# Will this change to a Trainium2 kernel pass its check?

The kernel runs 3 model parts in a row (ditxl, bertb, codegen350) on the 8 cores of one Trainium2 chip. It is written with Tile and Bass and kept as a source tree under src/, which a build step joins into one file. The check builds it, runs it in the instruction-level simulator with the race detector on, and compares the outputs with a reference. The source before the change passes.

## The change

~~~diff
--- a/src/bertb/layer.py
+++ b/src/bertb/layer.py
@@ -25,7 +25,7 @@
     prep.turn(c, c.pool, 0, c.s.ct_pool)
     prep.twice(c)
     qkv.pe(c)
-    warm(c, 8, c.a["bw_qkv"][:, 0, 0, 0:512])
+    warm(c, 8, c.a["bw_qkv"][:, 0, 0, 0:512], bank=0)
     steps(c, PE, {"S": attn.scores_pe, "T": attn.turn_pe, "X": attn.mix_pe})
     proj.pe(c)
     mlp.up_pe(c)
--- a/src/bertb/loads.py
+++ b/src/bertb/loads.py
@@ -12,7 +12,7 @@
     w = {n: c.x[f"bertb_w_{n}"][:, :].rearrange("(k p) c -> p k c", p=128) for n in ("q", "k", "v", "o", "up")}
     c.sp.wait_ge(c.s.m_pe, 3)
     issue_parts(c, AT, "up", PARTS["up"], c.a["bw_up"][:], w["up"])
-    c.sp.wait_ge(c.s.q_pe, 10)
+    c.sp.wait_ge(c.s.n_pe, 6)
     c.sp.wait_ge(c.s.rx_h2c, PER_SEND)
     for i, n in enumerate("qkv"):
         issue_parts(c, AT, n, PARTS[n], c.a["bw_qkv"][:, i, :, :], w[n])
--- a/src/common/blocks.py
+++ b/src/common/blocks.py
@@ -16,7 +16,7 @@
         for m, out in enumerate(outs):
             last = nc.tensor.matmul(out, lhsT(m, k), rhs(m, k), start=k == 0 and m == 0, stop=k == n_k - 1, skip_group_check=True)
     return last
-def warm(c, n, rhs, bank=0):
+def warm(c, n, rhs, bank):
     for _ in range(n):
         c.pe.matmul(c.a.bank(bank)[:, 0 : rhs.shape[-1]], c.a["id_b"][:], rhs, start=True, stop=True)
 def preload(c, func):
--- a/src/ditxl/attn.py
+++ b/src/ditxl/attn.py
@@ -2,14 +2,14 @@
 from src.common import exchange, softmax
 from src.common.blocks import transposes
 from src.ditxl.config import CHUNK, E, MY_T
+from src.ditxl.plan import BANKS
 ALU = mybir.AluOpType
 def two_banks(c, n):
-    return c.a.bank(2 * (n % 2), 2).rearrange("p (c s) -> p c s", c=2)[:, :, 0:CHUNK]
+    return c.a.bank(BANKS["scores"][n % 2], 2).rearrange("p (c s) -> p c s", c=2)[:, :, 0:CHUNK]
 def scores_pe(c, n):
     h, t = divmod(n, 6)
-    if t == 0:
-        c.pe.wait_ge(c.s.q_act, 2 + 2 * h)
-        c.pe.wait_ge(c.s.q_dve, 2 + 2 * h)
+    if n == 0:
+        c.pe.wait_ge(c.s.r_dve, 12)
     if n >= 2:
         c.pe.wait_ge(c.s.s_exp, n - 1)
     for i in (0, 1):
@@ -25,30 +25,36 @@
         c.act.wait_ge(c.s.t_pe, n - 3)
     out = c.a["dp"][:, n % 4, :].rearrange("p (c s) -> p c s", c=2)
     softmax.exp(c.nc, out, two_banks(c, n), c.a["dnmax"][:, n : n + 1]).then_inc(c.s.s_exp, 1)
+def turned(c, n):
+    return c.a.bank16(BANKS["turned"][n % 2])[:, 0:768]
 def turn_pe(c, n):
     c.pe.wait_ge(c.s.s_exp, n + 1)
     if n >= 2:
-        c.pe.wait_ge(c.s.t_ev, n - 1)
+        c.pe.wait_ge(*((c.s.t_act, n // 3) if n % 3 == 1 else (c.s.t_dve, n - 1 - (n - 1) // 3)))
     p = c.a["dp"][:, n % 4, :]
-    transposes(c.nc, c.a.bank16(4 + n % 2)[:, 0:768], [p[:, 128 * s : 128 * s + 128] for s in range(6)], c.a["id_b"]).then_inc(c.s.t_pe, 1)
-def turn_dve(c, n):
+    transposes(c.nc, turned(c, n), [p[:, 128 * s : 128 * s + 128] for s in range(6)], c.a["id_b"]).then_inc(c.s.t_pe, 1)
+def turn_out(c, n):
     h, t = divmod(n, 6)
-    c.dve.wait_ge(c.s.t_pe, n + 1)
-    src = c.a.bank16(4 + n % 2)[:, 0:768].rearrange("p (s t) -> p s t", s=6)
-    c.dve.tensor_copy(c.a["dpT"][:, h, :, 128 * t : 128 * t + 128], src).then_inc(c.s.t_ev, 1)
+    on_act = n % 3 == 2
+    (c.act if on_act else c.dve).wait_ge(c.s.t_pe, n + 1)
+    out, src = c.a["dpT"][:, h, :, 128 * t : 128 * t + 128], turned(c, n).rearrange("p (s t) -> p s t", s=6)
+    (c.act.copy if on_act else c.dve.tensor_copy)(out, src).then_inc(c.s.t_act if on_act else c.s.t_dve, 1)
 def mix_bank(c, half):
-    return c.a.bank(6 + half)[0:MY_T, 0 : 4 * (E + 1)].rearrange("p (j e) -> p j e", j=4)
+    return c.a.bank(BANKS["mix"][half])[0:MY_T, 0 : 4 * (E + 1)].rearrange("p (j e) -> p j e", j=4)
 def mix_pe(c, h):
-    c.pe.wait_ge(c.s.t_ev, 6 * h + 6)
+    c.pe.wait_ge(c.s.t_dve, 4 * h + 4)
+    c.pe.wait_ge(c.s.t_act, 2 * h + 2)
     c.pe.wait_ge(c.s.q_pool, 7)
     for half in (0, 1):
         if h == 1:
             c.pe.wait_ge(c.s.v_dve, half + 1)
+        elif half == 1:
+            c.pe.wait_ge(c.s.m_dve, 4)
         for j in range(4):
             at = MY_T * (4 * half + j)
             m = min(128, 768 - at)
             for s in range(6):
-                out = c.a.bank(6 + half)[0:m, (E + 1) * j : (E + 1) * (j + 1)]
+                out = c.a.bank(BANKS["mix"][half])[0:m, (E + 1) * j : (E + 1) * (j + 1)]
                 last = c.pe.matmul(out, c.a["dpT"][:, h, s, at : at + m], c.a["dv"][:, s, h, :], start=s == 0, stop=s == 5)
         last.then_inc(c.s.v_pe, 1)
 def mix_dve(c, h):
--- a/src/ditxl/gates.py
+++ b/src/ditxl/gates.py
@@ -1,23 +1,25 @@
 from src.ditxl.config import CHUNK, MY_T
+from src.ditxl.plan import BANKS
+FILLS = BANKS["gates"]
 GATES = ((18, "dgate2"), (45, "dgate5"))
 def dve(c):
     c.dve.drain()
     c.dve.tensor_copy(c.a["dmod_b"][:], c.a["dmod"][:]).then_inc(c.s.m_dve, 1)
-def pe(c, banks):
+def pe(c):
     c.pe.wait_ge(c.s.m_dve, 6)
     c.pe.wait_ge(c.s.v_dve, 4)
     for f in range(6):
-        if f >= len(banks):
-            c.pe.wait_ge(c.s.g_act, f + 1 - len(banks))
-        ps = c.a.bank(banks[f % len(banks)])
+        if f >= len(FILLS):
+            c.pe.wait_ge(c.s.g_act, f + 1 - len(FILLS))
+        ps = c.a.bank(FILLS[f % len(FILLS)])
         for i in range(3):
             k = GATES[f // 3][0] + 3 * (f % 3) + i
             column = c.a["dmod_b"][:, k : k + 1].to_broadcast([128, MY_T])
             last = c.pe.matmul(ps[0:MY_T, 128 * i : 128 * i + 128], column, c.a["id_b"][:], start=True, stop=True)
         last.then_inc(c.s.g_pe, 1)
-def act(c, banks):
+def act(c):
     for f in range(6):
         c.act.wait_ge(c.s.g_pe, f + 1)
         out = c.a[GATES[f // 3][1]][:, CHUNK * (f % 3) : CHUNK * (f % 3) + CHUNK]
-        c.act.copy(out, c.a.bank(banks[f % len(banks)])[0:MY_T, 0:CHUNK]).then_inc(c.s.g_act, 1)
+        c.act.copy(out, c.a.bank(FILLS[f % len(FILLS)])[0:MY_T, 0:CHUNK]).then_inc(c.s.g_act, 1)
 
--- a/src/ditxl/layer.py
+++ b/src/ditxl/layer.py
@@ -5,12 +5,13 @@
 from src.bertb import loads as bertb
 from src.codegen350 import loads as codegen350
 from src.ditxl import attn, gates, ln1, loads, mlp, mod, proj, qkv
+from src.ditxl.plan import BANKS
 AF = mybir.ActivationFunctionType
 SENDS = 10
 MLP_PE, MLP_DVE = "D0 D1 D2 U0 U1 W U2", "D0 D1 D2 U0 U1 U2"
-ATTN_PE = "Q0 Q1 S0 S1 Q2 T0 S2 Q3 T1 S3 T2 S4 M T3 S5 V0 T4 S6 V1 T5 S7 V2 T6 S8 V3 T7 S9 V4 T8 S10 V5 T9 S11 X0 T10 T11 X1"
-ATTN_ACT = "Q0 E0 Q2 E1 E2 E3 E4 E5 V0 E6 V1 E7 V2 E8 V3 E9 V4 E10 V5 E11"
-ATTN_DVE = "Q1 S0 S1 T0 S2 Q3 T1 S3 T2 S4 M T3 S5 T4 S6 T5 S7 T6 S8 T7 S9 T8 S10 T9 S11 X0 T10 T11 X1 N"
+ATTN_PE = "N0 N1 R0 N2 N3 R1 N4 N5 R2 S0 S1 T0 S2 T1 S3 M T2 S4 T3 S5 T4 S6 T5 S7 T6 S8 X0 T7 S9 T8 S10 T9 S11 T10 T11 X1"
+ATTN_ACT = "N0 N1 N2 N3 N4 N5 E0 E1 E2 E3 T2 E4 E5 E6 T5 E7 E8 E9 T8 E10 E11 T11"
+ATTN_DVE = "R0 R1 R2 S0 S1 T0 S2 T1 S3 M S4 T3 S5 T4 S6 S7 T6 S8 X0 T7 S9 S10 T9 S11 T10 X1 N"
 def run(c):
     loads.first(c)
     bertb.early(c)
@@ -26,8 +27,8 @@
     mod.first_send(c)
     for n in range(1, 6):
         ln1.tile_pool(c, n)
+    qkv.value_pool(c)
     mod.second_send(c)
-    qkv.value_pool(c)
     attn.mix_send(c, 0)
     attn.mix_send(c, 1)
     mlp.pad(c)
@@ -41,9 +42,9 @@
     mod.pack_pe(c)
     ln1.columns_pe(c)
     qkv.warm_pe(c)
-    steps(c, ATTN_PE, {"Q": qkv.pair_pe, "V": qkv.value_pe, "S": attn.scores_pe, "T": attn.turn_pe, "M": mod.second_pe, "X": attn.mix_pe})
-    warm(c, 8, c.a["dw_qkv"][:, 0, :, :].rearrange("p w e -> p (w e)"))
-    gates.pe(c, (6, 7, 0))
+    steps(c, ATTN_PE, {"N": qkv.rows_pe, "R": qkv.turn_pe, "S": attn.scores_pe, "T": attn.turn_pe, "M": mod.second_pe, "X": attn.mix_pe})
+    warm(c, 8, c.a["dw_qkv"][:, 0, :, :].rearrange("p w e -> p (w e)"), BANKS["wait"])
+    gates.pe(c)
     proj.pe(c)
     mlp.up_pe(c)
     steps(c, MLP_PE, {"D": mlp.down_pe, "U": mlp.sum_pe, "W": mlp.wait_pe})
@@ -53,8 +54,8 @@
     for n in range(6):
         ln1.tile_act(c, n)
     ln1.columns_out(c, (2, 5, 8), True)
-    steps(c, ATTN_ACT, {"Q": qkv.pair_out, "V": qkv.value_out, "E": attn.exp_act})
-    gates.act(c, (6, 7, 0))
+    steps(c, ATTN_ACT, {"N": qkv.rows_act, "E": attn.exp_act, "T": attn.turn_out})
+    gates.act(c)
     proj.act(c)
     preload(c, AF.Gelu_apprx_tanh)
     mlp.up_act(c)
@@ -69,7 +70,7 @@
         ln1.tile_dve(c, n)
     mod.total(c, 0, 18, "dmod_all", c.s.rx_mod)
     ln1.columns_out(c, (0, 1, 3, 4, 6, 7), False)
-    table = {"Q": qkv.pair_out, "S": attn.max_dve, "T": attn.turn_dve, "M": mod.second_dve, "X": attn.mix_dve}
+    table = {"R": qkv.turn_dve, "S": attn.max_dve, "T": attn.turn_out, "M": mod.second_dve, "X": attn.mix_dve}
     table["N"] = lambda c: mod.total(c, 18, 54, "dmod_all2", c.s.rx_mod2)
     steps(c, ATTN_DVE, table)
     gates.dve(c)
--- a/src/ditxl/ln1.py
+++ b/src/ditxl/ln1.py
@@ -4,9 +4,9 @@
 from src.common.stream import landed
 from src.ditxl.config import EPS, KT
 from src.ditxl.loads import AT
+from src.ditxl.plan import BANKS
 ALU, AF = mybir.AluOpType, mybir.ActivationFunctionType
 ORDER = (3, 4, 5, 0, 1, 2)
-BANKS = (2, 3, 4, 5, 6, 7)
 FILLS = KT
 def tile_dve(c, n):
     i = ORDER[n]
@@ -31,7 +31,7 @@
                 c.pe.wait_ge(c.s.l_act, 3 * half + 3)
             if g == 2 * f and f >= 6:
                 c.pe.wait_ge(*((c.s.l_evd, f - 5) if f < 8 else (c.s.l_eva, 1)))
-            ps = c.a.bank16(BANKS[f % 6])[:, 512 * (g % 2) : 512 * (g % 2) + 384]
+            ps = c.a.bank16(BANKS["columns"][f % 6])[:, 512 * (g % 2) : 512 * (g % 2) + 384]
             first = 0 if half else 3
             last = transposes(c.nc, ps, [c.a["dx"][:, first + i, 128 * k : 128 * k + 128] for i in range(3)], c.a["id_b"])
         last.then_inc(c.s.l_pe, 1)
@@ -42,7 +42,7 @@
         engine.wait_ge(c.s.l_pe, f + 1)
         for g in (2 * f, 2 * f + 1):
             half, k = divmod(g, KT)
-            src = c.a.bank16(BANKS[f % 6])[:, 512 * (g % 2) : 512 * (g % 2) + 384].rearrange("p (o i) -> p o i", o=8)
+            src = c.a.bank16(BANKS["columns"][f % 6])[:, 512 * (g % 2) : 512 * (g % 2) + 384].rearrange("p (o i) -> p o i", o=8)
             out = c.a["dhT"][:, k, :].rearrange("p (o h i) -> p o h i", o=8, h=2)[:, :, half, :]
             gain, bias = c.a["dmod"][:, 9 + k : 10 + k], c.a["dmod"][:, k : k + 1]
             if on_act:
--- a/src/ditxl/mlp.py
+++ b/src/ditxl/mlp.py
@@ -5,9 +5,9 @@
 from src.common.stream import landed, names
 from src.ditxl.config import CHUNK, COL_UP, D, HT, KT, MY_T, T
 from src.ditxl.loads import AT
+from src.ditxl.plan import BANKS
 ALU, AF = mybir.AluOpType, mybir.ActivationFunctionType
-DOWN = (4, 5, 6, 7, 0, 1)
-SUM = (2, 3, 2)
+DOWN, SUM = BANKS["down"], BANKS["sum"]
 ORDER = (2, 0, 1)
 def at(n):
     return slice(CHUNK * n, CHUNK * n + CHUNK)
@@ -16,12 +16,12 @@
     def product(n, k):
         m, half = divmod(n, 2)
         w = c.a["dw_up"][:, k, 128 * m : 128 * m + HT[m]]
-        return c.pe.matmul(c.a.bank(n % 8)[0 : HT[m], 0:CHUNK], w, h2[:, 4 * half : 4 * half + 4, k, :], start=k == 0, stop=k == KT - 1)
+        return c.pe.matmul(c.a.bank(BANKS["up"][n % 8])[0 : HT[m], 0:CHUNK], w, h2[:, 4 * half : 4 * half + 4, k, :], start=k == 0, stop=k == KT - 1)
     for n in names("w_up", 3):
         c.pe.wait_ge(*landed(c, AT[n]))
     c.pe.wait_ge(c.s.p_dve, 7)
     c.pe.wait_ge(c.s.p_act, 2)
-    warm(c, 20, c.a["dw_up"][:, 0, 0:512])
+    warm(c, 20, c.a["dw_up"][:, 0, 0:512], BANKS["wait"])
     for piece, rx in enumerate((c.s.rx_h2a, c.s.rx_h2b, c.s.rx_h2c)):
         c.pe.wait_ge(rx, exchange.PER_SEND)
         if piece < 2:
@@ -38,7 +38,7 @@
     for n in range(10):
         m, half = divmod(n, 2)
         c.act.wait_ge(c.s.u_pe, n + 1)
-        ps = c.a.bank(n % 8)[0 : HT[m], 0:CHUNK].rearrange("p (r c t) -> p r c t", r=4, c=6)
+        ps = c.a.bank(BANKS["up"][n % 8])[0 : HT[m], 0:CHUNK].rearrange("p (r c t) -> p r c t", r=4, c=6)
         out = c.a["dhidT"][0 : HT[m], m, :].rearrange("p (c r t) -> p r c t", c=6, r=8)[:, 4 * half : 4 * half + 4]
         bias = c.a["cols"][0 : HT[m], COL_UP + m : COL_UP + m + 1]
         c.act.activation(out, ps, AF.Gelu_apprx_tanh, bias=bias).then_inc(c.s.u_act, 1)
@@ -81,7 +81,7 @@
 def wait_pe(c):
     c.pe.wait_ge(c.s.d_dve, 9)
     c.pe.wait_ge(c.s.d_act, 9)
-    warm(c, 4, c.a["dw_down"][:, 0, 0:512], bank=DOWN[0])
+    warm(c, 6, c.a["dw_down"][:, 0, 0:512], bank=DOWN[0])
 def sum_pe(c, i):
     if i == 2:
         c.pe.wait_ge(c.s.f_dve, 1)
--- a/src/ditxl/mod.py
+++ b/src/ditxl/mod.py
@@ -3,8 +3,9 @@
 from src.common.blocks import transposes
 from src.common.stream import landed
 from src.bertb.config import COL_Q as BERT_Q, SCALE as BERT_SCALE
-from src.ditxl.config import COL_MOD, COL_Q, SCALE
+from src.ditxl.config import COL_MOD
 from src.ditxl.loads import AT, ROWS
+from src.ditxl.plan import BANKS
 ALU, AF, X = mybir.AluOpType, mybir.ActivationFunctionType, mybir.AxisListType
 PARTS = ((slice(0, 128), slice(0, 1)), (slice(0, 16), slice(1, 2)))
 def silu_act(c):
@@ -32,27 +33,27 @@
     c.pe.wait_ge(c.s.m_dve, 1)
     c.pe.wait_ge(*landed(c, AT["mod"]))
     c.pe.wait_ge(*landed(c, AT["mod16"]))
-    part(c, 0, 18, 0)
+    part(c, 0, 18, BANKS["mod"])
 def pack_pe(c):
     for n in ROWS:
         c.pe.wait_ge(*landed(c, AT[n]))
     c.pe.wait_ge(c.s.const, 2)
-    transposes(c.nc, c.a.bank16(1)[:, 0:128], [c.a["rows"][:]], c.a["id_b"]).then_inc(c.s.m_pe, 1)
+    transposes(c.nc, c.a.bank16(BANKS["pack"])[:, 0:128], [c.a["rows"][:]], c.a["id_b"]).then_inc(c.s.m_pe, 1)
 def first_act(c):
     c.act.wait_ge(c.s.m_pe, 1)
-    c.act.copy(c.a["dmod_part"][:, 0:18], c.a.bank(0)[:, 0:18]).then_inc(c.s.m_act, 1)
+    c.act.copy(c.a["dmod_part"][:, 0:18], c.a.bank(BANKS["mod"])[:, 0:18]).then_inc(c.s.m_act, 1)
 def first_send(c):
     c.pool.wait_ge(c.s.m_act, 3)
     exchange.gather(c, c.a["dmod_all"][:], c.a["dmod_part"][:, 0:18], c.s.rx_mod)
 def pack_dve(c):
     cols = c.a["cols"]
     c.dve.wait_ge(c.s.m_pe, 2)
-    c.dve.tensor_copy(cols[:], c.a.bank16(1)[:, 0:128])
+    c.dve.tensor_copy(cols[:], c.a.bank16(BANKS["pack"])[:, 0:128])
     c.dve.drain()
     c.dve.tensor_scalar(cols[:, BERT_Q : BERT_Q + 6], cols[:, BERT_Q : BERT_Q + 6], BERT_SCALE, None, op0=ALU.mult)
     for at in (COL_MOD + 9, COL_MOD + 36):
-        c.dve.tensor_scalar(cols[:, at : at + 9], cols[:, at : at + 9], 1.0, None, op0=ALU.add)
-    c.dve.tensor_scalar(c.a["dbq"][:], cols[0:72, COL_Q : COL_Q + 2], SCALE, None, op0=ALU.mult).then_inc(c.s.m_dve, 1)
+        last = c.dve.tensor_scalar(cols[:, at : at + 9], cols[:, at : at + 9], 1.0, None, op0=ALU.add)
+    last.then_inc(c.s.m_dve, 1)
 def total(c, lo, hi, name, rx):
     a, v = c.a, c.dve
     v.wait_ge(rx, exchange.PER_SEND)
@@ -62,11 +63,11 @@
 def second_pe(c):
     c.pe.wait_ge(*landed(c, AT["mod_b"]))
     c.pe.wait_ge(*landed(c, AT["mod16_b"]))
-    c.pe.wait_ge(c.s.q_dve, 4)
-    part(c, 18, 54, 7)
+    c.pe.wait_ge(c.s.n_act, 12)
+    part(c, 18, 54, BANKS["mod2"])
 def second_dve(c):
     c.dve.wait_ge(c.s.m_pe, 3)
-    c.dve.tensor_copy(c.a["dmod_part"][:, 18:54], c.a.bank(7)[:, 18:54]).then_inc(c.s.m_dve, 1)
+    c.dve.tensor_copy(c.a["dmod_part"][:, 18:54], c.a.bank(BANKS["mod2"])[:, 18:54]).then_inc(c.s.m_dve, 1)
 def second_send(c):
     c.pool.wait_ge(c.s.m_dve, 4)
     exchange.gather(c, c.a["dmod_all2"][:], c.a["dmod_part"][:, 18:54], c.s.rx_mod2)
--- a/src/ditxl/plan.py
+++ b/src/ditxl/plan.py
@@ -7,7 +7,7 @@
     "r4": [[("dw_o", (128, KT, D), BF)], [("drecv", (MY_T, 8, D), BF)]],
     "r5": [[("dw_up", (128, KT, HID), BF), ("dw_down", (128, 5, D), BF)]],
     "r6": [
-        [("dqk", (72, 2, 2, T), BF), ("dv", (128, 6, 2, E + 1), BF), ("dpT", (128, 2, 6, T), BF), ("dp", (128, 4, T), BF)],
+        [("dqk_rows", (128, 6, 2 * MY_E), BF), ("dqk", (72, 2, 2, T), BF), ("dv", (128, 6, 2, E + 1), BF), ("dpT", (128, 2, 6, T), BF), ("dp", (128, 4, T), BF)],
         [("dh2_all", (128, 8, KT * MY_T), BF), ("dhidT", (128, 5, T), BF), ("dsend", (128, 6, D), BF)],
     ],
     "kt": [[("dgap", (128, 2304), BF),
@@ -16,7 +16,7 @@
         ("dy", (MY_T, D), BF),
         ("dcond", (128, 2), BF), ("dtanh", (128, 2), F32), ("dsilu", (128, 2), BF),
         ("dmod_part", (128, 54), F32), ("dmod_all", (128, 8, 18), F32), ("dmod_all2", (128, 8, 36), F32), ("dmod", (128, 54), F32), ("dmod_b", (128, 54), BF),
-        ("dst", (128, 6, 18), F32), ("dmv", (128, 6, 2), F32), ("drstd", (128, 6), F32), ("dnb", (128, 6), F32), ("dbq", (72, 2), F32),
+        ("dst", (128, 6, 18), F32), ("dmv", (128, 6, 2), F32), ("drstd", (128, 6), F32), ("dnb", (128, 6), F32),
         ("dnmax", (128, 12), F32), ("drinv", (MY_T, 16), F32), ("dbv", (128, MY_E), BF),
         ("dx_own", (MY_T, D), BF), ("dbo", (1, D), BF), ("dbd", (MY_T, D), BF),
         ("dxn2", (MY_T, D), BF), ("dmix", (MY_T, 8, MY_E), BF), ("dmix_all", (MY_T, 8, MY_E), BF),
@@ -24,4 +24,11 @@
         ("dtmp", (MY_T, CHUNK), F32),
     ]],
 }
+BANKS = {
+    "mod": 0, "pack": 1, "columns": (2, 3, 4, 5, 6, 7),
+    "rows": (6, 7), "turned": (4, 5), "scores": (0, 2), "mod2": 7, "mix": (6, 7), "gates": (6, 7, 0),
+    "mixT": (4, 5), "proj": (1, 2, 3), "pieces": (6, 7, 4),
+    "up": (0, 1, 2, 3, 4, 5, 6, 7), "down": (4, 5, 6, 7, 0, 1), "sum": (2, 3, 2),
+    "wait": 0,
+}
 
--- a/src/ditxl/proj.py
+++ b/src/ditxl/proj.py
@@ -4,22 +4,23 @@
 from src.common.stream import landed, names
 from src.ditxl.config import CHUNK, EPS, KT, MY_T
 from src.ditxl.loads import AT
+from src.ditxl.plan import BANKS
 ALU, AF = mybir.AluOpType, mybir.ActivationFunctionType
 HALVES = (range(0, 5), range(5, KT))
-PIECES = (6, 7, 4)
 def at(n):
     return slice(CHUNK * n, CHUNK * n + CHUNK)
 def tile(k):
     return slice(MY_T * k, MY_T * k + MY_T)
-def turned(c, bank, ks):
-    return c.a.bank16(bank)[:, 0 : MY_T * len(ks)]
+def turned(c, i, ks):
+    return c.a.bank16(BANKS["mixT"][i])[:, 0 : MY_T * len(ks)]
 def pe(c):
     a, s = c.a, c.s
     mix = a["dmix_all"][:].rearrange("p r f -> p (r f)")
     c.pe.wait_ge(s.rx_mix, 2 * exchange.PER_SEND)
-    c.pe.wait_ge(s.t_ev, 12)
+    c.pe.wait_ge(s.t_dve, 8)
+    c.pe.wait_ge(s.t_act, 4)
     for i, ks in enumerate(HALVES):
-        transposes(c.nc, turned(c, 4 + i, ks), [mix[:, 128 * k : 128 * k + 128] for k in ks], a["id_b"]).then_inc(s.p_pe, 1)
+        transposes(c.nc, turned(c, i, ks), [mix[:, 128 * k : 128 * k + 128] for k in ks], a["id_b"]).then_inc(s.p_pe, 1)
     c.pe.wait_ge(s.s_exp, 12)
     for n in (*names("wo", 3), "bo"):
         c.pe.wait_ge(*landed(c, AT[n]))
@@ -27,9 +28,9 @@
         for k in range(KT):
             if n == 0 and k in (0, 5):
                 c.pe.wait_ge(s.p_act if k else s.p_dve, 1)
-            c.pe.matmul(a.bank(1 + n)[0:MY_T, 0:CHUNK], a["dmixT"][:, tile(k)], a["dw_o"][:, k, at(n)], start=k == 0, stop=False)
+            c.pe.matmul(a.bank(BANKS["proj"][n])[0:MY_T, 0:CHUNK], a["dmixT"][:, tile(k)], a["dw_o"][:, k, at(n)], start=k == 0, stop=False)
         bias = a["dbo"][:, at(n)]
-        c.pe.matmul(a.bank(1 + n)[0:MY_T, 0:CHUNK], a["ones_b"][0:1, 0:MY_T], bias, start=False, stop=True).then_inc(s.p_pe, 1)
+        c.pe.matmul(a.bank(BANKS["proj"][n])[0:MY_T, 0:CHUNK], a["ones_b"][0:1, 0:MY_T], bias, start=False, stop=True).then_inc(s.p_pe, 1)
     c.pe.wait_ge(s.g_act, 6)
     for n in range(3):
         c.pe.wait_ge(s.p_dve, 3 + n)
@@ -38,7 +39,7 @@
             last = transposes(c.nc, piece_bank(c, n)[:, tile(i)], [t], a["perm"])
         last.then_inc(s.p_pe, 1)
 def piece_bank(c, n):
-    return c.a.bank16(PIECES[n])[:, 0 : 3 * MY_T]
+    return c.a.bank16(BANKS["pieces"][n])[:, 0 : 3 * MY_T]
 def piece_out(c, n):
     a = c.a
     (c.act if n == 1 else c.dve).wait_ge(c.s.p_pe, 6 + n)
@@ -56,14 +57,14 @@
 def dve(c):
     a, s, v = c.a, c.s, c.dve
     v.wait_ge(s.p_pe, 1)
-    v.tensor_copy(a["dmixT"][:, 0 : 5 * MY_T], turned(c, 4, HALVES[0])).then_inc(s.p_dve, 1)
+    v.tensor_copy(a["dmixT"][:, 0 : 5 * MY_T], turned(c, 0, HALVES[0])).then_inc(s.p_dve, 1)
     v.wait_ge(s.g_act, 3)
     for n in ("own1", "own0"):
         v.wait_ge(*landed(c, AT[n]))
     st, mv = a["dst"][0:MY_T, 0, :], a["dmv"][0:MY_T, 0, :]
     for n in range(3):
         v.wait_ge(s.p_pe, 3 + n)
-        v.tensor_tensor(a["dtmp"][:], a.bank(1 + n)[0:MY_T, 0:CHUNK], a["dgate2"][:, at(n)], ALU.mult)
+        v.tensor_tensor(a["dtmp"][:], a.bank(BANKS["proj"][n])[0:MY_T, 0:CHUNK], a["dgate2"][:, at(n)], ALU.mult)
         v.drain()
         v.tensor_tensor(a["dx1"][:, at(n)], a["dtmp"][:], a["dx_own"][:, at(n)], ALU.add)
         v.drain()
@@ -78,7 +79,7 @@
 def act(c):
     a, s = c.a, c.s
     c.act.wait_ge(s.p_pe, 2)
-    c.act.copy(a["dmixT"][:, 5 * MY_T :], turned(c, 5, HALVES[1])).then_inc(s.p_act, 1)
+    c.act.copy(a["dmixT"][:, 5 * MY_T :], turned(c, 1, HALVES[1])).then_inc(s.p_act, 1)
     piece_out(c, 1)
 def send(c):
     for n, (sem, count, rx) in enumerate(((c.s.p_dve, 6, c.s.rx_h2a), (c.s.p_act, 2, c.s.rx_h2b), (c.s.p_dve, 7, c.s.rx_h2c))):
--- a/src/ditxl/qkv.py
+++ b/src/ditxl/qkv.py
@@ -1,64 +1,63 @@
 from concourse import mybir
-from src.common.blocks import warm
+from src.common.blocks import transposes, warm
 from src.common.stream import landed
-from src.ditxl.config import CHUNK, COL_K, E, KT, MY_E, SCALE
+from src.ditxl.config import COL_K, COL_Q, E, KT, MY_E, SCALE
 from src.ditxl.loads import AT
-ALU, AF = mybir.AluOpType, mybir.ActivationFunctionType
-PAIRS = (6, 4, 6, 6)
+from src.ditxl.plan import BANKS
+ALU = mybir.AluOpType
 def ones(c):
     c.pool.memset(c.a["dv"][:, :, :, E : E + 1], 1.0).then_inc(c.s.q_pool, 1)
 def warm_pe(c):
-    c.pe.wait_ge(c.s.m_dve, 2)
     c.pe.wait_ge(c.s.m_act, 3)
     for n in ("wq", "wk", "wv"):
         c.pe.wait_ge(*landed(c, AT[n]))
-    warm(c, 8, c.a["dw_qkv"][:, 0, :, :].rearrange("p w e -> p (w e)"))
-def pair_pe(c, n):
-    h, which = divmod(n, 2)
-    if n == 0:
+    warm(c, 8, c.a["dw_qkv"][:, 0, :, :].rearrange("p w e -> p (w e)"), BANKS["wait"])
+def rows_bank(c, t):
+    return c.a.bank(BANKS["rows"][t % 2])[:, 0 : 3 * MY_E]
+def rows_pe(c, t):
+    if t == 0:
         c.pe.wait_ge(c.s.l_evd, 6)
         c.pe.wait_ge(c.s.l_eva, 3)
-    if n < 2:
-        c.pe.wait_ge(*landed(c, AT["wk" if which else "wq"]))
-    else:
-        c.pe.wait_ge(c.s.q_act, 2 * n - 2)
+    if t >= 2:
+        c.pe.wait_ge(c.s.n_act, 2 * t - 2)
     for k in range(KT):
-        for i in (0, 1):
-            ps = c.a.bank(PAIRS[n] + i)[0:E, 0:CHUNK]
-            w = c.a["dw_qkv"][:, k, which, E * h : E * h + E]
-            last = c.pe.matmul(ps, w, c.a["dhT"][:, k, CHUNK * i : CHUNK * i + CHUNK], start=k == 0, stop=k == KT - 1)
-    last.then_inc(c.s.q_pe, 1)
-def pair_out(c, n):
-    h, which = divmod(n, 2)
-    (c.dve if which else c.act).wait_ge(c.s.q_pe, n + 1)
-    if which == 0:
-        c.act.wait_ge(c.s.m_dve, 2)
-    for i in (0, 1):
-        ps, out = c.a.bank(PAIRS[n] + i)[0:E, 0:CHUNK], c.a["dqk"][:, which, h, CHUNK * i : CHUNK * i + CHUNK]
-        if which:
-            c.dve.tensor_scalar(out, ps, c.a["cols"][0:E, COL_K + h : COL_K + h + 1], None, op0=ALU.add).then_inc(c.s.q_dve, 1)
-        else:
-            c.act.activation(out, ps, AF.Identity, bias=c.a["dbq"][:, h : h + 1], scale=SCALE).then_inc(c.s.q_act, 1)
-def value_pe(c, t):
-    if t == 0:
-        c.pe.wait_ge(*landed(c, AT["wv"]))
-    if t == 0:
-        c.pe.wait_ge(c.s.q_dve, 4)
-    elif t == 1:
-        c.pe.wait_ge(c.s.m_dve, 4)
-    else:
-        c.pe.wait_ge(c.s.q_act, 3 + t)
-    ps = c.a.bank(6 + t % 2)[:, 0:MY_E]
-    for k in range(KT):
-        last = c.pe.matmul(ps, c.a["dhT"][:, k, 128 * t : 128 * t + 128], c.a["dw_qkv"][:, k, 2, :], start=k == 0, stop=k == KT - 1)
-    last.then_inc(c.s.q_pe, 1)
-def value_out(c, t):
-    c.act.wait_ge(c.s.q_pe, 5 + t)
-    c.act.copy(c.a["dv"][:, t, :, 0:E], c.a.bank(6 + t % 2)[:, 0:MY_E].rearrange("p (h e) -> p h e", h=2)).then_inc(c.s.q_act, 1)
+        w = c.a["dw_qkv"][:, k, :, :].rearrange("p w e -> p (w e)")
+        last = c.pe.matmul(rows_bank(c, t), c.a["dhT"][:, k, 128 * t : 128 * t + 128], w, start=k == 0, stop=k == KT - 1)
+    last.then_inc(c.s.n_pe, 1)
+def rows_act(c, t):
+    c.act.wait_ge(c.s.n_pe, t + 1)
+    ps = rows_bank(c, t)
+    c.act.copy(c.a["dqk_rows"][:, t, :], ps[:, 0 : 2 * MY_E]).then_inc(c.s.n_act, 1)
+    c.act.copy(c.a["dv"][:, t, :, 0:E], ps[:, 2 * MY_E :].rearrange("p (h e) -> p h e", h=2)).then_inc(c.s.n_act, 1)
+def turned(c, f, which, h):
+    at = 256 * (2 * which + h)
+    return c.a.bank16(BANKS["turned"][f % 2])[0:E, at : at + 256]
+def turn_pe(c, f):
+    c.pe.wait_ge(c.s.n_act, 4 * f + 3)
+    if f == 2:
+        c.pe.wait_ge(c.s.r_dve, 4)
+    for which in (0, 1):
+        for h in (0, 1):
+            at = MY_E * which + E * h
+            ins = [c.a["dqk_rows"][:, t, at : at + E] for t in (2 * f, 2 * f + 1)]
+            last = transposes(c.nc, turned(c, f, which, h), ins, c.a["id_b"])
+    last.then_inc(c.s.r_pe, 1)
+def turn_dve(c, f):
+    c.dve.wait_ge(c.s.r_pe, f + 1)
+    for which in (0, 1):
+        for h in (0, 1):
+            out, ps = c.a["dqk"][:, which, h, 256 * f : 256 * f + 256], turned(c, f, which, h)
+            col = (COL_Q, COL_K)[which] + h
+            bias = c.a["cols"][0:E, col : col + 1]
+            if which == 0:
+                last = c.dve.tensor_scalar(out, ps, bias, SCALE, op0=ALU.add, op1=ALU.mult)
+            else:
+                last = c.dve.tensor_scalar(out, ps, bias, None, op0=ALU.add)
+            last.then_inc(c.s.r_dve, 1)
 def value_pool(c):
     c.pool.wait_ge(*landed(c, AT["bv"]))
     for t in range(6):
-        c.pool.wait_ge(c.s.q_act, 5 + t)
+        c.pool.wait_ge(c.s.n_act, 2 * t + 2)
         v = c.a["dv"][:, t, :, 0:E]
         c.pool.tensor_tensor(v, v, c.a["dbv"][:].rearrange("p (h e) -> p h e", h=2), ALU.add).then_inc(c.s.q_pool, 1)
 
~~~

## Review

The diff reworks the ditxl attention front end and changes one bertb wait to n_pe. How does src/ditxl/layer.py order the engines around the attention steps?

~~~text
$ cat -n src/ditxl/layer.py | sed -n '1,80p'
1	from src.common import consts
2	from concourse import mybir
3	from src.common.blocks import preload, warm
4	from src.common.order import steps
5	from src.bertb import loads as bertb
6	from src.codegen350 import loads as codegen350
7	from src.ditxl import attn, gates, ln1, loads, mlp, mod, proj, qkv
8	AF = mybir.ActivationFunctionType
9	SENDS = 10
10	MLP_PE, MLP_DVE = "D0 D1 D2 U0 U1 W U2", "D0 D1 D2 U0 U1 U2"
11	ATTN_PE = "Q0 Q1 S0 S1 Q2 T0 S2 Q3 T1 S3 T2 S4 M T3 S5 V0 T4 S6 V1 T5 S7 V2 T6 S8 V3 T7 S9 V4 T8 S10 V5 T9 S11 X0 T10 T11 X1"
12	ATTN_ACT = "Q0 E0 Q2 E1 E2 E3 E4 E5 V0 E6 V1 E7 V2 E8 V3 E9 V4 E10 V5 E11"
13	ATTN_DVE = "Q1 S0 S1 T0 S2 Q3 T1 S3 T2 S4 M T3 S5 T4 S6 T5 S7 T6 S8 T7 S9 T8 S10 T9 S11 X0 T10 T11 X1 N"
14	def run(c):
15	    loads.first(c)
16	    bertb.early(c)
17	    codegen350.early_up(c)
18	    pool(c)
19	    pe(c)
20	    act(c)
21	    dve(c)
22	def pool(c):
23	    consts.make(c)
24	    qkv.ones(c)
25	    ln1.tile_pool(c, 0)
26	    mod.first_send(c)
27	    for n in range(1, 6):
28	        ln1.tile_pool(c, n)
29	    mod.second_send(c)
30	    qkv.value_pool(c)
31	    attn.mix_send(c, 0)
32	    attn.mix_send(c, 1)
33	    mlp.pad(c)
34	    proj.pool_rstd(c)
35	    proj.send(c)
36	    mlp.residual(c)
37	    mlp.down_send(c)
38	    c.pool.wait_ge(c.s.tx, SENDS * c.pool.remote_dma_broadcast_local_sem_inc)
39	def pe(c):
40	    mod.first_pe(c)
41	    mod.pack_pe(c)
42	    ln1.columns_pe(c)
43	    qkv.warm_pe(c)
44	    steps(c, ATTN_PE, {"Q": qkv.pair_pe, "V": qkv.value_pe, "S": attn.scores_pe, "T": attn.turn_pe, "M": mod.second_pe, "X": attn.mix_pe})
45	    warm(c, 8, c.a["dw_qkv"][:, 0, :, :].rearrange("p w e -> p (w e)"))
46	    gates.pe(c, (6, 7, 0))
47	    proj.pe(c)
48	    mlp.up_pe(c)
49	    steps(c, MLP_PE, {"D": mlp.down_pe, "U": mlp.sum_pe, "W": mlp.wait_pe})
50	def act(c):
51	    mod.silu_act(c)
52	    mod.first_act(c)
53	    for n in range(6):
54	        ln1.tile_act(c, n)
55	    ln1.columns_out(c, (2, 5, 8), True)
56	    steps(c, ATTN_ACT, {"Q": qkv.pair_out, "V": qkv.value_out, "E": attn.exp_act})
57	    gates.act(c, (6, 7, 0))
58	    proj.act(c)
59	    preload(c, AF.Gelu_apprx_tanh)
60	    mlp.up_act(c)
61	    for i in range(3):
62	        mlp.down_out(c, i, 1)
63	def dve(c):
64	    mod.silu_dve(c)
65	    for n in range(2):
66	        ln1.tile_dve(c, n)
67	    mod.pack_dve(c)
68	    for n in range(2, 6):
69	        ln1.tile_dve(c, n)
70	    mod.total(c, 0, 18, "dmod_all", c.s.rx_mod)
71	    ln1.columns_out(c, (0, 1, 3, 4, 6, 7), False)
72	    table = {"Q": qkv.pair_out, "S": attn.max_dve, "T": attn.turn_dve, "M": mod.second_dve, "X": attn.mix_dve}
73	    table["N"] = lambda c: mod.total(c, 18, 54, "dmod_all2", c.s.rx_mod2)
74	    steps(c, ATTN_DVE, table)
75	    gates.dve(c)
76	    proj.dve(c)
77	    steps(c, MLP_DVE, {"D": lambda c, i: mlp.down_out(c, i, 0), "U": mlp.sum_dve})
~~~

layer.py gives step lists for PE, ACT and DVE and the order of the calls on Pool. Which files make up src, so that the place where the SBUF layout is set can be found?

~~~text
$ wc -l src/*
    1 src/NAME
   51 src/bertb/attn.py
    8 src/bertb/config.py
   47 src/bertb/layer.py
   28 src/bertb/loads.py
   77 src/bertb/mlp.py
   23 src/bertb/plan.py
   68 src/bertb/proj.py
   74 src/bertb/qkv.py
  206 src/build.py
  108 src/codegen350/attn.py
   25 src/codegen350/config.py
   32 src/codegen350/layer.py
   41 src/codegen350/loads.py
   78 src/codegen350/mlp.py
   23 src/codegen350/plan.py
   55 src/codegen350/prep.py
   56 src/codegen350/qkv.py
   44 src/common/arena.py
   23 src/common/blocks.py
   31 src/common/consts.py
   10 src/common/exchange.py
   16 src/common/norms.py
   31 src/common/order.py
    6 src/common/softmax.py
   14 src/common/stream.py
   65 src/ditxl/attn.py
   25 src/ditxl/config.py
   22 src/ditxl/gates.py
   77 src/ditxl/layer.py
   52 src/ditxl/ln1.py
   52 src/ditxl/loads.py
  105 src/ditxl/mlp.py
   72 src/ditxl/mod.py
   26 src/ditxl/plan.py
   87 src/ditxl/proj.py
   63 src/ditxl/qkv.py
    7 src/main.py
   26 src/schedule.py
 1855 total
~~~

The file list names src/common/arena.py and src/ditxl/plan.py as likely homes of memory. How does arena.py place regions and banks?

~~~text
$ cat -n src/common/arena.py | sed -n '1,44p'
1	from concourse import mybir
2	BF, F32 = mybir.dt.bfloat16, mybir.dt.float32
3	SIZE = {BF: 2, F32: 4}
4	BANK = 512
5	FIRST = 16512
6	SIZES = {"const": 8192, "r1": 36864, "r2": 27648, "r3": 9216, "r4": 20736, "r5": 21888, "r6": 36864, "act": 30720, "kt": 20480}
7	REGIONS, _at = {}, FIRST
8	for _name, _bytes in SIZES.items():
9	    REGIONS[_name] = (_at, _bytes)
10	    _at += _bytes
11	class Arena:
12	    def __init__(self, nc, plans):
13	        self.nc, self.where, self.made, self.used = nc, {}, {}, {}
14	        for plan in plans:
15	            for region, tenants in plan.items():
16	                base, size = REGIONS[region]
17	                for tenant in tenants:
18	                    at = 0
19	                    for name, shape, dtype in tenant:
20	                        assert name not in self.where, name
21	                        self.where[name] = (base + at, shape, dtype)
22	                        n = SIZE[dtype]
23	                        for d in shape[1:]:
24	                            n *= d
25	                        at += -(-n // 32) * 32
26	                    assert at <= size, (region, [t[0] for t in tenant], at, size)
27	        slab = nc.alloc_sbuf_tensor("arena", [128, sum(SIZES.values()) // 2], BF)
28	        assert nc.sbuf_base <= FIRST + sum(SIZES.values()) + 32, (nc.sbuf_base, slab)
29	        self.psum = nc.alloc_psum_tensor("psum", [128, 8 * BANK], F32)
30	    def __getitem__(self, name):
31	        if name not in self.made:
32	            offset, shape, dtype = self.where[name]
33	            self.made[name] = self.nc.alloc_sbuf_tensor_at(name, list(shape), dtype, offset=offset)
34	        self.used[name] = self.made[name]
35	        return self.made[name]
36	    def dram(self, name, shape, dtype):
37	        if name not in self.made:
38	            self.made[name] = self.nc.dram_tensor(name, list(shape), dtype, addr_space="Shared")
39	        self.used[name] = self.made[name]
40	        return self.made[name]
41	    def bank(self, i, n=1):
42	        return self.psum[:, i * BANK : (i + n) * BANK]
43	    def bank16(self, i, n=1):
44	        return self.bank(i, n).bitcast(BF)
~~~

arena.py shows fixed regions with r6 at 36864 bytes and an assertion on overflow. The file list places the layout of the ditxl tiles likely in src/ditxl/plan.py, where the diff adds dqk_rows to a tile list of region r6. What tiles stand in each region before the change?

~~~text
$ cat -n src/ditxl/plan.py | sed -n '1,26p'
1	from src.common.arena import BF, F32
2	from src.ditxl.config import CHUNK, D, E, HID, KT, MY_E, MY_T, T
3	PLAN = {
4	    "r1": [[("dw_mod", (128, 6 * D), BF), ("dw_mod16", (16, 6 * D), BF)]],
5	    "r2": [[("dx", (128, 6, D), BF), ("dhT", (128, KT, T), BF)]],
6	    "r3": [[("dw_qkv", (128, KT, 3, MY_E), BF)]],
7	    "r4": [[("dw_o", (128, KT, D), BF)], [("drecv", (MY_T, 8, D), BF)]],
8	    "r5": [[("dw_up", (128, KT, HID), BF), ("dw_down", (128, 5, D), BF)]],
9	    "r6": [
10	        [("dqk", (72, 2, 2, T), BF), ("dv", (128, 6, 2, E + 1), BF), ("dpT", (128, 2, 6, T), BF), ("dp", (128, 4, T), BF)],
11	        [("dh2_all", (128, 8, KT * MY_T), BF), ("dhidT", (128, 5, T), BF), ("dsend", (128, 6, D), BF)],
12	    ],
13	    "kt": [[("dgap", (128, 2304), BF),
14	            ("dgate2", (MY_T, D), F32), ("dgate5", (MY_T, D), F32), ("dx1", (MY_T, D), F32)]],
15	    "act": [[
16	        ("dy", (MY_T, D), BF),
17	        ("dcond", (128, 2), BF), ("dtanh", (128, 2), F32), ("dsilu", (128, 2), BF),
18	        ("dmod_part", (128, 54), F32), ("dmod_all", (128, 8, 18), F32), ("dmod_all2", (128, 8, 36), F32), ("dmod", (128, 54), F32), ("dmod_b", (128, 54), BF),
19	        ("dst", (128, 6, 18), F32), ("dmv", (128, 6, 2), F32), ("drstd", (128, 6), F32), ("dnb", (128, 6), F32), ("dbq", (72, 2), F32),
20	        ("dnmax", (128, 12), F32), ("drinv", (MY_T, 16), F32), ("dbv", (128, MY_E), BF),
21	        ("dx_own", (MY_T, D), BF), ("dbo", (1, D), BF), ("dbd", (MY_T, D), BF),
22	        ("dxn2", (MY_T, D), BF), ("dmix", (MY_T, 8, MY_E), BF), ("dmix_all", (MY_T, 8, MY_E), BF),
23	        ("dmixT", (128, KT * MY_T), BF), ("dh2T", (128, KT * MY_T), BF),
24	        ("dtmp", (MY_T, CHUNK), F32),
25	    ]],
26	}
~~~

plan.py shows r6 has two tenants. layer.py puts attn steps on PE, ACT and DVE. What do scores, maximum, mix and send in src/ditxl/attn.py read and wait for before the change?

~~~text
$ cat -n src/ditxl/attn.py | sed -n '1,65p'
1	from concourse import mybir
2	from src.common import exchange, softmax
3	from src.common.blocks import transposes
4	from src.ditxl.config import CHUNK, E, MY_T
5	ALU = mybir.AluOpType
6	def two_banks(c, n):
7	    return c.a.bank(2 * (n % 2), 2).rearrange("p (c s) -> p c s", c=2)[:, :, 0:CHUNK]
8	def scores_pe(c, n):
9	    h, t = divmod(n, 6)
10	    if t == 0:
11	        c.pe.wait_ge(c.s.q_act, 2 + 2 * h)
12	        c.pe.wait_ge(c.s.q_dve, 2 + 2 * h)
13	    if n >= 2:
14	        c.pe.wait_ge(c.s.s_exp, n - 1)
15	    for i in (0, 1):
16	        q, k = c.a["dqk"][:, 0, h, 128 * t : 128 * t + 128], c.a["dqk"][:, 1, h, CHUNK * i : CHUNK * i + CHUNK]
17	        last = c.pe.matmul(two_banks(c, n)[:, i, :], q, k, start=True, stop=True)
18	    last.then_inc(c.s.s_pe, 1)
19	def max_dve(c, n):
20	    c.dve.wait_ge(c.s.s_pe, n + 1)
21	    softmax.minus_max(c.nc, c.a["dnmax"][:, n : n + 1], two_banks(c, n)).then_inc(c.s.s_max, 1)
22	def exp_act(c, n):
23	    c.act.wait_ge(c.s.s_max, n + 1)
24	    if n >= 4:
25	        c.act.wait_ge(c.s.t_pe, n - 3)
26	    out = c.a["dp"][:, n % 4, :].rearrange("p (c s) -> p c s", c=2)
27	    softmax.exp(c.nc, out, two_banks(c, n), c.a["dnmax"][:, n : n + 1]).then_inc(c.s.s_exp, 1)
28	def turn_pe(c, n):
29	    c.pe.wait_ge(c.s.s_exp, n + 1)
30	    if n >= 2:
31	        c.pe.wait_ge(c.s.t_ev, n - 1)
32	    p = c.a["dp"][:, n % 4, :]
33	    transposes(c.nc, c.a.bank16(4 + n % 2)[:, 0:768], [p[:, 128 * s : 128 * s + 128] for s in range(6)], c.a["id_b"]).then_inc(c.s.t_pe, 1)
34	def turn_dve(c, n):
35	    h, t = divmod(n, 6)
36	    c.dve.wait_ge(c.s.t_pe, n + 1)
37	    src = c.a.bank16(4 + n % 2)[:, 0:768].rearrange("p (s t) -> p s t", s=6)
38	    c.dve.tensor_copy(c.a["dpT"][:, h, :, 128 * t : 128 * t + 128], src).then_inc(c.s.t_ev, 1)
39	def mix_bank(c, half):
40	    return c.a.bank(6 + half)[0:MY_T, 0 : 4 * (E + 1)].rearrange("p (j e) -> p j e", j=4)
41	def mix_pe(c, h):
42	    c.pe.wait_ge(c.s.t_ev, 6 * h + 6)
43	    c.pe.wait_ge(c.s.q_pool, 7)
44	    for half in (0, 1):
45	        if h == 1:
46	            c.pe.wait_ge(c.s.v_dve, half + 1)
47	        for j in range(4):
48	            at = MY_T * (4 * half + j)
49	            m = min(128, 768 - at)
50	            for s in range(6):
51	                out = c.a.bank(6 + half)[0:m, (E + 1) * j : (E + 1) * (j + 1)]
52	                last = c.pe.matmul(out, c.a["dpT"][:, h, s, at : at + m], c.a["dv"][:, s, h, :], start=s == 0, stop=s == 5)
53	        last.then_inc(c.s.v_pe, 1)
54	def mix_dve(c, h):
55	    for half in (0, 1):
56	        c.dve.wait_ge(c.s.v_pe, 2 * h + half + 1)
57	        ps, r = mix_bank(c, half), c.a["drinv"][:, 8 * h + 4 * half : 8 * h + 4 * half + 4]
58	        c.dve.reciprocal(r, ps[:, :, E])
59	        c.dve.drain()
60	        out = c.a["dmix"][:, 4 * half : 4 * half + 4, E * h : E * h + E]
61	        c.dve.tensor_tensor(out, ps[:, :, 0:E], r.unsqueeze(2).to_broadcast([MY_T, 4, E]), ALU.mult).then_inc(c.s.v_dve, 1)
62	def mix_send(c, h):
63	    c.pool.wait_ge(c.s.v_dve, 2 * h + 2)
64	    at = slice(E * h, E * h + E)
65	    exchange.all_to_all(c, c.a["dmix_all"][:, :, at], c.a["dmix"][:, :, at], c.s.rx_mix)
~~~

layer.py runs mod.first_pe, pack and second steps around the change, and the diff drops dbq there. What do the counts m_dve, m_pe and m_act in mod.py cover?

~~~text
$ cat -n src/ditxl/mod.py | sed -n '1,72p'
1	from concourse import mybir
2	from src.common import exchange
3	from src.common.blocks import transposes
4	from src.common.stream import landed
5	from src.bertb.config import COL_Q as BERT_Q, SCALE as BERT_SCALE
6	from src.ditxl.config import COL_MOD, COL_Q, SCALE
7	from src.ditxl.loads import AT, ROWS
8	ALU, AF, X = mybir.AluOpType, mybir.ActivationFunctionType, mybir.AxisListType
9	PARTS = ((slice(0, 128), slice(0, 1)), (slice(0, 16), slice(1, 2)))
10	def silu_act(c):
11	    c.act.wait_ge(*landed(c, AT["cond"]))
12	    c.act.wait_ge(*landed(c, AT["cond16"]))
13	    for p, i in PARTS:
14	        c.act.activation(c.a["dtanh"][p, i], c.a["dcond"][p, i], AF.Tanh, scale=0.5).then_inc(c.s.m_act, 1)
15	def silu_dve(c):
16	    c.dve.wait_ge(c.s.m_act, 2)
17	    for p, i in PARTS:
18	        t = c.a["dtanh"][p, i]
19	        c.dve.tensor_scalar(t, t, 1.0, 0.5, op0=ALU.add, op1=ALU.mult)
20	    c.dve.drain()
21	    for p, i in PARTS:
22	        last = c.dve.tensor_tensor(c.a["dsilu"][p, i], c.a["dtanh"][p, i], c.a["dcond"][p, i], ALU.mult)
23	    last.then_inc(c.s.m_dve, 1)
24	def part(c, lo, hi, bank):
25	    ps, a = c.a.bank(bank), c.a
26	    for w, (p, i) in zip(("dw_mod", "dw_mod16"), PARTS):
27	        for m in range(lo, hi):
28	            first, end = i.start == 0 and m == lo, i.start == 1
29	            last = c.pe.matmul(ps[:, m : m + 1], a[w][:, 128 * m : 128 * m + 128], a["dsilu"][p, i], start=first, stop=end, skip_group_check=True)
30	    last.then_inc(c.s.m_pe, 1)
31	def first_pe(c):
32	    c.pe.wait_ge(c.s.m_dve, 1)
33	    c.pe.wait_ge(*landed(c, AT["mod"]))
34	    c.pe.wait_ge(*landed(c, AT["mod16"]))
35	    part(c, 0, 18, 0)
36	def pack_pe(c):
37	    for n in ROWS:
38	        c.pe.wait_ge(*landed(c, AT[n]))
39	    c.pe.wait_ge(c.s.const, 2)
40	    transposes(c.nc, c.a.bank16(1)[:, 0:128], [c.a["rows"][:]], c.a["id_b"]).then_inc(c.s.m_pe, 1)
41	def first_act(c):
42	    c.act.wait_ge(c.s.m_pe, 1)
43	    c.act.copy(c.a["dmod_part"][:, 0:18], c.a.bank(0)[:, 0:18]).then_inc(c.s.m_act, 1)
44	def first_send(c):
45	    c.pool.wait_ge(c.s.m_act, 3)
46	    exchange.gather(c, c.a["dmod_all"][:], c.a["dmod_part"][:, 0:18], c.s.rx_mod)
47	def pack_dve(c):
48	    cols = c.a["cols"]
49	    c.dve.wait_ge(c.s.m_pe, 2)
50	    c.dve.tensor_copy(cols[:], c.a.bank16(1)[:, 0:128])
51	    c.dve.drain()
52	    c.dve.tensor_scalar(cols[:, BERT_Q : BERT_Q + 6], cols[:, BERT_Q : BERT_Q + 6], BERT_SCALE, None, op0=ALU.mult)
53	    for at in (COL_MOD + 9, COL_MOD + 36):
54	        c.dve.tensor_scalar(cols[:, at : at + 9], cols[:, at : at + 9], 1.0, None, op0=ALU.add)
55	    c.dve.tensor_scalar(c.a["dbq"][:], cols[0:72, COL_Q : COL_Q + 2], SCALE, None, op0=ALU.mult).then_inc(c.s.m_dve, 1)
56	def total(c, lo, hi, name, rx):
57	    a, v = c.a, c.dve
58	    v.wait_ge(rx, exchange.PER_SEND)
59	    v.tensor_reduce(a["dmod"][:, lo:hi], a[name][:].rearrange("p r m -> p m r"), X.X, ALU.add)
60	    v.drain()
61	    v.tensor_tensor(a["dmod"][:, lo:hi], a["dmod"][:, lo:hi], a["cols"][:, COL_MOD + lo : COL_MOD + hi], ALU.add).then_inc(c.s.m_dve, 1)
62	def second_pe(c):
63	    c.pe.wait_ge(*landed(c, AT["mod_b"]))
64	    c.pe.wait_ge(*landed(c, AT["mod16_b"]))
65	    c.pe.wait_ge(c.s.q_dve, 4)
66	    part(c, 18, 54, 7)
67	def second_dve(c):
68	    c.dve.wait_ge(c.s.m_pe, 3)
69	    c.dve.tensor_copy(c.a["dmod_part"][:, 18:54], c.a.bank(7)[:, 18:54]).then_inc(c.s.m_dve, 1)
70	def second_send(c):
71	    c.pool.wait_ge(c.s.m_dve, 4)
72	    exchange.gather(c, c.a["dmod_all2"][:], c.a["dmod_part"][:, 18:54], c.s.rx_mod2)
~~~

The diff makes the bank argument of warm mandatory in src/common/blocks.py. Hazards open: r6 layout shift, banks 0 to 7 reuse, n_act, r_dve, t_dve and t_act counts, step order cycles, the early bw_qkv load, and stale warm callers. Which lines in src call warm, and which name bw_qkv or a region tenant in r2, r3, r6 or act?

~~~text
$ grep -rnE '\bwarm\(|import.*\bwarm\b|getattr\(c\.s|def transposes|r6"|"act":|"r2":|"r3":|bw_qkv' src
src/ditxl/layer.py:3:from src.common.blocks import preload, warm
src/ditxl/layer.py:45:    warm(c, 8, c.a["dw_qkv"][:, 0, :, :].rearrange("p w e -> p (w e)"))
src/ditxl/mlp.py:4:from src.common.blocks import warm
src/ditxl/mlp.py:24:    warm(c, 20, c.a["dw_up"][:, 0, 0:512])
src/ditxl/mlp.py:84:    warm(c, 4, c.a["dw_down"][:, 0, 0:512], bank=DOWN[0])
src/ditxl/plan.py:5:    "r2": [[("dx", (128, 6, D), BF), ("dhT", (128, KT, T), BF)]],
src/ditxl/plan.py:6:    "r3": [[("dw_qkv", (128, KT, 3, MY_E), BF)]],
src/ditxl/plan.py:9:    "r6": [
src/ditxl/plan.py:15:    "act": [[
src/ditxl/qkv.py:2:from src.common.blocks import warm
src/ditxl/qkv.py:15:    warm(c, 8, c.a["dw_qkv"][:, 0, :, :].rearrange("p w e -> p (w e)"))
src/common/arena.py:6:SIZES = {"const": 8192, "r1": 36864, "r2": 27648, "r3": 9216, "r4": 20736, "r5": 21888, "r6": 36864, "act": 30720, "kt": 20480}
src/common/order.py:13:            engine.drain().then_inc(getattr(c.s, f"end_{name}_{n}"), 1)
src/common/order.py:17:            done[getattr(c.s, f"end_{name}_{n}"), 1] = used
src/common/blocks.py:1:def transposes(nc, out, ins, identity):
src/common/blocks.py:19:def warm(c, n, rhs, bank=0):
src/bertb/proj.py:3:from src.common.blocks import transposes, warm
src/bertb/proj.py:32:    warm(c, 12, a["bw_up"][:, 0, 0:512], bank=2)
src/bertb/layer.py:2:from src.common.blocks import preload, warm
src/bertb/layer.py:28:    warm(c, 8, c.a["bw_qkv"][:, 0, 0, 0:512])
src/bertb/plan.py:6:    "r2": [[("bw_qkv", (128, 3, KT, D), BF)]],
src/bertb/plan.py:7:    "r3": [[("bw_o", (128, KT, D), BF)]],
src/bertb/plan.py:9:    "r6": [[("bw_down", (128, HM, D), BF)]],
src/bertb/plan.py:14:    "act": [[
src/bertb/loads.py:18:        issue_parts(c, AT, n, PARTS[n], c.a["bw_qkv"][:, i, :, :], w[n])
src/bertb/qkv.py:24:    w = a["bw_qkv"]
src/codegen350/plan.py:5:    "r2": [[
src/codegen350/plan.py:9:    "r3": [[("cw", (128, 3, KT, 128), BF), ("ccos", (128, 16), BF), ("csin", (128, 16), BF)]],
src/codegen350/plan.py:12:    "r6": [[("cv", (128, I, 2, 256), BF)]],
src/codegen350/plan.py:13:    "act": [[
~~~

bertb.early is called in layer.py before the engines and its wait changes from q_pe 10 to n_pe 6. What loads does bertb/loads.py issue, into which tiles, and behind which waits?

~~~text
$ cat -n src/bertb/loads.py | sed -n '1,28p'
1	from src.common.exchange import PER_SEND
2	from src.common.stream import issue, issue_parts, names
3	from src.bertb.config import MY_T
4	from src.bertb.plan import VECTORS
5	from src.ditxl.loads import LOADS as BEFORE
6	PARTS = {"up": 6, "q": 2, "k": 2, "v": 2, "o": 2, "down": 6, "next_up": 2}
7	NAMES = [n for w in ("up", "q", "k", "v", "o", "next_up", *VECTORS, "down") for n in (names(w, PARTS[w]) if w in PARTS else [w])]
8	AT = {n: BEFORE + i for i, n in enumerate(NAMES)}
9	LOADS = BEFORE + len(NAMES)
10	KEYS = dict(zip(VECTORS, ("b_v", "b_o", "g_a", "b_a", "b_down", "g_m", "b_m")))
11	def early(c):
12	    w = {n: c.x[f"bertb_w_{n}"][:, :].rearrange("(k p) c -> p k c", p=128) for n in ("q", "k", "v", "o", "up")}
13	    c.sp.wait_ge(c.s.m_pe, 3)
14	    issue_parts(c, AT, "up", PARTS["up"], c.a["bw_up"][:], w["up"])
15	    c.sp.wait_ge(c.s.q_pe, 10)
16	    c.sp.wait_ge(c.s.rx_h2c, PER_SEND)
17	    for i, n in enumerate("qkv"):
18	        issue_parts(c, AT, n, PARTS[n], c.a["bw_qkv"][:, i, :, :], w[n])
19	    issue_parts(c, AT, "o", PARTS["o"], c.a["bw_o"][:], w["o"])
20	def vectors(c):
21	    for n in VECTORS:
22	        issue(c, AT[n], c.a[n][:], c.x[f"bertb_{KEYS[n]}"][:].partition_broadcast(MY_T))
23	def late(c):
24	    src = c.x["bertb_w_down"][:, :].rearrange("(m p r) c -> p m r c", p=128, r=4)
25	    for m, n in enumerate(names("down", PARTS["down"])):
26	        issue(c, AT[n], c.a["bw_down"][:, 4 * m : 4 * m + 4, :], src[:, m])
27	def parts(weight):
28	    return [AT[n] for n in names(weight, PARTS[weight])]
~~~

qkv.value_pool now stands ahead of mod.second_send on Pool and needs bv, and second_pe needs mod_b. In which order does src/ditxl/loads.py issue bv, mod_b, wq, wk and wv, and behind which waits?

~~~text
$ cat -n src/ditxl/loads.py | sed -n '1,52p'
1	from concourse import bass
2	from src.common.stream import issue, issue_parts, names
3	from src.ditxl.config import D, HALF, MY_T
4	ROWS = ["b_mod", "up", "up64", "bq", "bk", "bga", "bba", "bbq", "bbk", "cg", "cb", "cup"]
5	NAMES = ["x3", "cond", "cond16", "mod", "mod16", "x4", *ROWS, "x5", "x0", "x1", "x2", "wq", "wk", "wv", "mod_b", "mod16_b", "bv", "bup"]
6	NAMES += [*names("wo", 3), "own1", "own0", "bo", "bd", *names("w_up", 3), *names("w_down", 2), "w_down64"]
7	AT = {n: i for i, n in enumerate(NAMES)}
8	LOADS = len(NAMES)
9	def first(c):
10	    a, x = c.a, c.x
11	    def load(name, out, src):
12	        issue(c, AT[name], out, src)
13	    def tile(i):
14	        load(f"x{i}", a["dx"][:, i, :], x["ditxl_x"][128 * i : 128 * i + 128, :])
15	    cond, w, rows = x["ditxl_cond"], x["ditxl_w_mod"], a["rows"]
16	    tile(3)
17	    load("cond", a["dcond"][:, 0:1], cond[0:1, 0:128].rearrange("o p -> p o"))
18	    load("cond16", a["dcond"][0:16, 1:2], cond[0:1, 128:144].rearrange("o p -> p o"))
19	    load("mod", a["dw_mod"][:, : 2 * D], w[0:128, : 2 * D])
20	    load("mod16", a["dw_mod16"][:, : 2 * D], w[128:144, : 2 * D])
21	    def vector(name, key, at, n, p):
22	        load(name, rows[at : at + n, 0:p], x[key].rearrange("(n p) -> n p", p=p))
23	    tile(4)
24	    c.sp.wait_ge(c.s.const, 1)
25	    vector("b_mod", "ditxl_b_mod", 0, 54, 128)
26	    load("up", rows[54:58, :], x["ditxl_b_up"][0:512].rearrange("(n p) -> n p", p=128))
27	    load("up64", rows[58:59, 0:64], x["ditxl_b_up"][512:576].rearrange("(n p) -> n p", p=64))
28	    vector("bq", "ditxl_b_q", 59, 2, 72)
29	    vector("bk", "ditxl_b_k", 61, 2, 72)
30	    for name, key, at, n in (
31	        ("bga", "bertb_g_a", 63, 6), ("bba", "bertb_b_a", 69, 6), ("bbq", "bertb_b_q", 75, 6), ("bbk", "bertb_b_k", 81, 6),
32	        ("cg", "codegen350_g_a", 87, 8), ("cb", "codegen350_b_a", 95, 8), ("cup", "codegen350_b_up", 103, 4),
33	    ):
34	        vector(name, key, at, n, 128)
35	    for i in (5, 0, 1, 2):
36	        tile(i)
37	    for n in "qkv":
38	        load(f"w{n}", a["dw_qkv"][:, :, "qkv".index(n), :], x[f"ditxl_w_{n}"][:, :].rearrange("(k p) c -> p k c", p=128))
39	    load("mod_b", a["dw_mod"][:, 2 * D :], w[0:128, 2 * D :])
40	    load("mod16_b", a["dw_mod16"][:, 2 * D :], w[128:144, 2 * D :])
41	    load("bv", a["dbv"][:], x["ditxl_b_v"][:].partition_broadcast(128))
42	    load("bup", a["bup_cols"][:].rearrange("p (m r) -> p m r", r=4), x["bertb_b_up"].rearrange("(m p r) -> p m r", p=128, r=4))
43	    issue_parts(c, AT, "wo", 3, a["dw_o"][:], x["ditxl_w_o"][:, :].rearrange("(k p) c -> p k c", p=128))
44	    pid = c.sp.partition_id()
45	    load("own1", a["dx_own"][0:48, :], x["ditxl_x"][bass.ds(pid * 48 + HALF, 48), :])
46	    load("own0", a["dx_own"][48:96, :], x["ditxl_x"][bass.ds(pid * 48, 48), :])
47	    load("bo", a["dbo"][:], x["ditxl_b_o"][:].partition_broadcast(1))
48	    load("bd", a["dbd"][:], x["ditxl_b_down"][:].partition_broadcast(MY_T))
49	    issue_parts(c, AT, "w_up", 3, a["dw_up"][:], x["ditxl_w_up"][:, :].rearrange("(k p) c -> p k c", p=128))
50	    wd = x["ditxl_w_down"]
51	    issue_parts(c, AT, "w_down", 2, a["dw_down"][:, 0:4, :], wd[0:512, :].rearrange("(k p) c -> p k c", p=128))
52	    load("w_down64", a["dw_down"][0:64, 4, :], wd[512:576, :])
~~~

Tile sizes depend on constants that no line has shown. What values do E, MY_E, MY_T, CHUNK, KT, T, COL_Q and COL_K hold in src/ditxl/config.py?

~~~text
$ cat -n src/ditxl/config.py | sed -n '1,25p'
1	T, D, HEADS, E = 768, 1152, 16, 72
2	SCALE = 0.11785113
3	EPS = 1e-6
4	KT = D // 128
5	MY_HEADS = 2
6	MY_E = MY_HEADS * E
7	MY_T = T // 8
8	HALF = T // 2
9	HID = 4608 // 8
10	HT = [128, 128, 128, 128, 64]
11	CHUNK = 384
12	SHARD = {
13	    "ditxl_cond": (None, ("core_a", "core_b", "hbm")),
14	    "ditxl_w_mod": (("core_a", "core_b", "hbm"), None),
15	    "ditxl_w_q": (None, ("core_a", "core_b", "hbm")),
16	    "ditxl_w_k": (None, ("core_a", "core_b", "hbm")),
17	    "ditxl_w_v": (None, ("core_a", "core_b", "hbm")),
18	    "ditxl_b_q": (("core_a", "core_b", "hbm"),),
19	    "ditxl_b_k": (("core_a", "core_b", "hbm"),),
20	    "ditxl_b_v": (("core_a", "core_b", "hbm"),),
21	    "ditxl_w_up": (None, ("core_a", "core_b", "hbm")),
22	    "ditxl_b_up": (("core_a", "core_b", "hbm"),),
23	    "ditxl_w_down": (("core_a", "core_b", "hbm"), None),
24	}
25	COL_MOD, COL_UP, COL_Q, COL_K = 0, 54, 59, 61
~~~

mlp.pad stands on Pool after mix_send, and the second r6 tenant holds dsend and dhidT. Which lines of src/ditxl/mlp.py write these, and behind which waits?

~~~text
$ cat -n src/ditxl/mlp.py | sed -n '12,90p'
12	def at(n):
13	    return slice(CHUNK * n, CHUNK * n + CHUNK)
14	def up_pe(c):
15	    h2 = c.a["dh2_all"][:].rearrange("p r (k t) -> p r k t", k=KT)
16	    def product(n, k):
17	        m, half = divmod(n, 2)
18	        w = c.a["dw_up"][:, k, 128 * m : 128 * m + HT[m]]
19	        return c.pe.matmul(c.a.bank(n % 8)[0 : HT[m], 0:CHUNK], w, h2[:, 4 * half : 4 * half + 4, k, :], start=k == 0, stop=k == KT - 1)
20	    for n in names("w_up", 3):
21	        c.pe.wait_ge(*landed(c, AT[n]))
22	    c.pe.wait_ge(c.s.p_dve, 7)
23	    c.pe.wait_ge(c.s.p_act, 2)
24	    warm(c, 20, c.a["dw_up"][:, 0, 0:512])
25	    for piece, rx in enumerate((c.s.rx_h2a, c.s.rx_h2b, c.s.rx_h2c)):
26	        c.pe.wait_ge(rx, exchange.PER_SEND)
27	        if piece < 2:
28	            for k in range(3 * piece, 3 * piece + 3):
29	                for n in range(8):
30	                    product(n, k)
31	    for n in range(10):
32	        if n >= 8:
33	            c.pe.wait_ge(c.s.u_act, n - 7)
34	        for k in range(6 if n < 8 else 0, KT):
35	            last = product(n, k)
36	        last.then_inc(c.s.u_pe, 1)
37	def up_act(c):
38	    for n in range(10):
39	        m, half = divmod(n, 2)
40	        c.act.wait_ge(c.s.u_pe, n + 1)
41	        ps = c.a.bank(n % 8)[0 : HT[m], 0:CHUNK].rearrange("p (r c t) -> p r c t", r=4, c=6)
42	        out = c.a["dhidT"][0 : HT[m], m, :].rearrange("p (c r t) -> p r c t", c=6, r=8)[:, 4 * half : 4 * half + 4]
43	        bias = c.a["cols"][0 : HT[m], COL_UP + m : COL_UP + m + 1]
44	        c.act.activation(out, ps, AF.Gelu_apprx_tanh, bias=bias).then_inc(c.s.u_act, 1)
45	def down_pe(c, i):
46	    if i == 0:
47	        for n in (*names("w_down", 2), "w_down64"):
48	            c.pe.wait_ge(*landed(c, AT[n]))
49	        c.pe.wait_ge(c.s.u_act, 10)
50	        c.pe.wait_ge(c.s.d_pool, 2)
51	    for q in range(6 * i, 6 * i + 6):
52	        if q >= 6:
53	            c.pe.wait_ge(c.s.d_act if q % 2 else c.s.d_dve, q // 2 - 2)
54	        for m in range(5):
55	            hid = c.a["dhidT"][:, m, 128 * (q % 6) : 128 * (q % 6) + 128]
56	            last = c.pe.matmul(c.a.bank(DOWN[q % 6])[:, 0:CHUNK], hid, c.a["dw_down"][:, m, at(ORDER[i])], start=m == 0, stop=m == 4)
57	        last.then_inc(c.s.d_pe, 1)
58	def down_out(c, i, odd):
59	    for q in range(6 * i + odd, 6 * i + 6, 2):
60	        (c.act if odd else c.dve).wait_ge(c.s.d_pe, q + 1)
61	        out, ps = c.a["dsend"][:, q % 6, at(ORDER[i])], c.a.bank(DOWN[q % 6])[:, 0:CHUNK]
62	        (c.act.copy if odd else c.dve.tensor_copy)(out, ps).then_inc(c.s.d_act if odd else c.s.d_dve, 1)
63	def down_send(c):
64	    for i, rx in enumerate((c.s.rx_rs0, c.s.rx_rs1, c.s.rx_rs2)):
65	        c.pool.wait_ge(c.s.d_dve, 3 * i + 3)
66	        c.pool.wait_ge(c.s.d_act, 3 * i + 3)
67	        exchange.send(c, c.a["drecv"][:, :, at(ORDER[i])], c.a["dsend"][:, :, at(ORDER[i])], rx, rearrange="R (S p) t f -> S (p t) R f")
68	def pad(c):
69	    c.pool.drain()
70	    c.pool.memset(c.a["dw_down"][64:128, 4, :], 0.0).then_inc(c.s.d_pool, 1)
71	    c.pool.wait_ge(c.s.v_pe, 4)
72	    c.pool.memset(c.a["dhidT"][64:128, 4, :], 0.0).then_inc(c.s.d_pool, 1)
73	    c.pool.drain()
74	def residual(c):
75	    c.pool.wait_ge(*landed(c, AT["bd"]))
76	    c.pool.wait_ge(c.s.p_dve, 5)
77	    c.pool.wait_ge(c.s.g_act, 6)
78	    c.pool.tensor_tensor(c.a["dgate2"][:], c.a["dgate5"][:], c.a["dbd"][:], ALU.mult)
79	    c.pool.drain()
80	    c.pool.tensor_tensor(c.a["dx1"][:], c.a["dx1"][:], c.a["dgate2"][:], ALU.add).then_inc(c.s.f_pool, 1)
81	def wait_pe(c):
82	    c.pe.wait_ge(c.s.d_dve, 9)
83	    c.pe.wait_ge(c.s.d_act, 9)
84	    warm(c, 4, c.a["dw_down"][:, 0, 0:512], bank=DOWN[0])
85	def sum_pe(c, i):
86	    if i == 2:
87	        c.pe.wait_ge(c.s.f_dve, 1)
88	    c.pe.wait_ge((c.s.rx_rs0, c.s.rx_rs1, c.s.rx_rs2)[i], exchange.PER_SEND)
89	    for r in range(8):
90	        last = c.pe.matmul(c.a.bank(SUM[i])[0:MY_T, 0:CHUNK], c.a["id_b"][0:MY_T, 0:MY_T], c.a["drecv"][:, r, at(ORDER[i])], start=r == 0, stop=r == 7)
~~~

The diff replaces t_ev 12 in src/ditxl/proj.py by t_dve 8 and t_act 4 and keeps banks 4 and 5 for the mixed transposes. What else does proj.py wait for ahead of its bank and tile writes?

~~~text
$ cat -n src/ditxl/proj.py | sed -n '9,87p'
9	PIECES = (6, 7, 4)
10	def at(n):
11	    return slice(CHUNK * n, CHUNK * n + CHUNK)
12	def tile(k):
13	    return slice(MY_T * k, MY_T * k + MY_T)
14	def turned(c, bank, ks):
15	    return c.a.bank16(bank)[:, 0 : MY_T * len(ks)]
16	def pe(c):
17	    a, s = c.a, c.s
18	    mix = a["dmix_all"][:].rearrange("p r f -> p (r f)")
19	    c.pe.wait_ge(s.rx_mix, 2 * exchange.PER_SEND)
20	    c.pe.wait_ge(s.t_ev, 12)
21	    for i, ks in enumerate(HALVES):
22	        transposes(c.nc, turned(c, 4 + i, ks), [mix[:, 128 * k : 128 * k + 128] for k in ks], a["id_b"]).then_inc(s.p_pe, 1)
23	    c.pe.wait_ge(s.s_exp, 12)
24	    for n in (*names("wo", 3), "bo"):
25	        c.pe.wait_ge(*landed(c, AT[n]))
26	    for n in range(3):
27	        for k in range(KT):
28	            if n == 0 and k in (0, 5):
29	                c.pe.wait_ge(s.p_act if k else s.p_dve, 1)
30	            c.pe.matmul(a.bank(1 + n)[0:MY_T, 0:CHUNK], a["dmixT"][:, tile(k)], a["dw_o"][:, k, at(n)], start=k == 0, stop=False)
31	        bias = a["dbo"][:, at(n)]
32	        c.pe.matmul(a.bank(1 + n)[0:MY_T, 0:CHUNK], a["ones_b"][0:1, 0:MY_T], bias, start=False, stop=True).then_inc(s.p_pe, 1)
33	    c.pe.wait_ge(s.g_act, 6)
34	    for n in range(3):
35	        c.pe.wait_ge(s.p_dve, 3 + n)
36	        ins = [a["dxn2"][:, 128 * k : 128 * k + 128] for k in range(3 * n, 3 * n + 3)]
37	        for i, t in enumerate(ins):
38	            last = transposes(c.nc, piece_bank(c, n)[:, tile(i)], [t], a["perm"])
39	        last.then_inc(s.p_pe, 1)
40	def piece_bank(c, n):
41	    return c.a.bank16(PIECES[n])[:, 0 : 3 * MY_T]
42	def piece_out(c, n):
43	    a = c.a
44	    (c.act if n == 1 else c.dve).wait_ge(c.s.p_pe, 6 + n)
45	    for i in range(3):
46	        k = 3 * n + i
47	        gain, bias = a["dmod"][:, 36 + k : 37 + k], a["dmod"][:, 27 + k : 28 + k]
48	        if n == 1:
49	            last = c.act.activation(a["dh2T"][:, tile(k)], piece_bank(c, n)[:, tile(i)], AF.Identity, bias=bias, scale=gain)
50	        else:
51	            last = c.dve.tensor_scalar(a["dh2T"][:, tile(k)], piece_bank(c, n)[:, tile(i)], gain, bias, op0=ALU.mult, op1=ALU.add)
52	    last.then_inc(c.s.p_act if n == 1 else c.s.p_dve, 1)
53	def pool_rstd(c):
54	    c.pool.wait_ge(c.s.p_dve, 2)
55	    norms.rstd(c, c.a["drstd"][0:MY_T, 0:1], c.a["dmv"][0:MY_T, 0, 1:2], EPS).then_inc(c.s.p_pool, 1)
56	def dve(c):
57	    a, s, v = c.a, c.s, c.dve
58	    v.wait_ge(s.p_pe, 1)
59	    v.tensor_copy(a["dmixT"][:, 0 : 5 * MY_T], turned(c, 4, HALVES[0])).then_inc(s.p_dve, 1)
60	    v.wait_ge(s.g_act, 3)
61	    for n in ("own1", "own0"):
62	        v.wait_ge(*landed(c, AT[n]))
63	    st, mv = a["dst"][0:MY_T, 0, :], a["dmv"][0:MY_T, 0, :]
64	    for n in range(3):
65	        v.wait_ge(s.p_pe, 3 + n)
66	        v.tensor_tensor(a["dtmp"][:], a.bank(1 + n)[0:MY_T, 0:CHUNK], a["dgate2"][:, at(n)], ALU.mult)
67	        v.drain()
68	        v.tensor_tensor(a["dx1"][:, at(n)], a["dtmp"][:], a["dx_own"][:, at(n)], ALU.add)
69	        v.drain()
70	        v.bn_stats(st[:, 6 * n : 6 * n + 6], a["dx1"][:, at(n)])
71	    v.drain()
72	    v.bn_aggr(mv, st).then_inc(s.p_dve, 1)
73	    v.wait_ge(s.p_pool, 1)
74	    for n in range(3):
75	        norms.shift_scale(c.nc, a["dxn2"][:, at(n)], a["dx1"][:, at(n)], mv[:, 0:1], a["drstd"][0:MY_T, 0:1]).then_inc(s.p_dve, 1)
76	    piece_out(c, 0)
77	    piece_out(c, 2)
78	def act(c):
79	    a, s = c.a, c.s
80	    c.act.wait_ge(s.p_pe, 2)
81	    c.act.copy(a["dmixT"][:, 5 * MY_T :], turned(c, 5, HALVES[1])).then_inc(s.p_act, 1)
82	    piece_out(c, 1)
83	def send(c):
84	    for n, (sem, count, rx) in enumerate(((c.s.p_dve, 6, c.s.rx_h2a), (c.s.p_act, 2, c.s.rx_h2b), (c.s.p_dve, 7, c.s.rx_h2c))):
85	        c.pool.wait_ge(sem, count)
86	        at = slice(3 * MY_T * n, 3 * MY_T * n + 3 * MY_T)
87	        exchange.gather(c, c.a["dh2_all"][:, :, at], c.a["dh2T"][:, at], rx)
~~~

config.py, mlp.py and proj.py gave the counts and sizes. Rounding tolerance stays unseen and is weighed as open. Does the check of the changed kernel agree?

## Verdict

1. The change computes Q, K and V rows together, transposes the Q and K rows on PE, and gives every third dpT copy to ACT.
2. Memory: dqk_rows takes 128-partition rows of 6*288*2 = 3456 bytes; r6 becomes 3456+6144+1760+18432+6144 = 35936, below 36864 (arena.py 6, 26). Remote dh2_all writes follow rx_mix (proj.py 19), which follows v_dve; mlp.py 71 waits v_pe 4.
3. Banks 6 and 7: n_act 2t-2 covers both copies of t-2; second_pe waits n_act 12; mix half 1 waits m_dve 4, formerly met by value_pe.
4. Banks 4 and 5: r_dve 4 frees bank 4 for f=2; scores wait r_dve 12; T4, T7, T10 wait t_act 1, 2, 3, the others from T2 on the matching t_dve counts; mix waits 4h+4 and 2h+2.
5. Each new count has one incrementing engine; turn_dve gives 3*4 = 12.
6. The PE, ACT and DVE step lists and the Pool order were walked from N0 to X1 without a cycle; value_pool needs n_act 12 and bv, neither behind second_send.
7. bw_qkv overwrites r2: n_pe 6 ends the dhT reads; the load of bw_o into r3, which the PE warm reads, stays behind rx_h2c as before.
8. Callers of warm all give a bank after the change.
9. Open: extra BF16 rounding of Q and K before the bias; likely harmless.

Forecast: passes.

## The check

~~~text
tile_stack_ditxl_bertb_codegen350.py: 37 modules, 1704 lines
Relative error of output 0 in the simulator: 2.542e-03
Relative error of output 1 in the simulator: 4.536e-03
Relative error of output 2 in the simulator: 6.053e-03
1 passed
~~~

## What the pass rests on

The check passed with relative errors of 2.542e-03, 4.536e-03 and 6.053e-03, which closes the open rounding question. Before S0, the r_dve 12 wait of scores_pe brings all of dqk to PE. Where in lib does the simulator raise RaceCondition and the uninitialized-read message?

~~~text
$ grep -rnE 'RaceCondition|potentially conflicting with|uninitialized' lib/concourse/bass_interp.py
(library or docs, not printed)
~~~

The pass leaves src holding the changed kernel. Which lines of src/ditxl/attn.py now carry the r_dve, t_act and m_dve waits?

~~~text
$ cat -n src/ditxl/attn.py | sed -n '7,60p'
7	def two_banks(c, n):
8	    return c.a.bank(BANKS["scores"][n % 2], 2).rearrange("p (c s) -> p c s", c=2)[:, :, 0:CHUNK]
9	def scores_pe(c, n):
10	    h, t = divmod(n, 6)
11	    if n == 0:
12	        c.pe.wait_ge(c.s.r_dve, 12)
13	    if n >= 2:
14	        c.pe.wait_ge(c.s.s_exp, n - 1)
15	    for i in (0, 1):
16	        q, k = c.a["dqk"][:, 0, h, 128 * t : 128 * t + 128], c.a["dqk"][:, 1, h, CHUNK * i : CHUNK * i + CHUNK]
17	        last = c.pe.matmul(two_banks(c, n)[:, i, :], q, k, start=True, stop=True)
18	    last.then_inc(c.s.s_pe, 1)
19	def max_dve(c, n):
20	    c.dve.wait_ge(c.s.s_pe, n + 1)
21	    softmax.minus_max(c.nc, c.a["dnmax"][:, n : n + 1], two_banks(c, n)).then_inc(c.s.s_max, 1)
22	def exp_act(c, n):
23	    c.act.wait_ge(c.s.s_max, n + 1)
24	    if n >= 4:
25	        c.act.wait_ge(c.s.t_pe, n - 3)
26	    out = c.a["dp"][:, n % 4, :].rearrange("p (c s) -> p c s", c=2)
27	    softmax.exp(c.nc, out, two_banks(c, n), c.a["dnmax"][:, n : n + 1]).then_inc(c.s.s_exp, 1)
28	def turned(c, n):
29	    return c.a.bank16(BANKS["turned"][n % 2])[:, 0:768]
30	def turn_pe(c, n):
31	    c.pe.wait_ge(c.s.s_exp, n + 1)
32	    if n >= 2:
33	        c.pe.wait_ge(*((c.s.t_act, n // 3) if n % 3 == 1 else (c.s.t_dve, n - 1 - (n - 1) // 3)))
34	    p = c.a["dp"][:, n % 4, :]
35	    transposes(c.nc, turned(c, n), [p[:, 128 * s : 128 * s + 128] for s in range(6)], c.a["id_b"]).then_inc(c.s.t_pe, 1)
36	def turn_out(c, n):
37	    h, t = divmod(n, 6)
38	    on_act = n % 3 == 2
39	    (c.act if on_act else c.dve).wait_ge(c.s.t_pe, n + 1)
40	    out, src = c.a["dpT"][:, h, :, 128 * t : 128 * t + 128], turned(c, n).rearrange("p (s t) -> p s t", s=6)
41	    (c.act.copy if on_act else c.dve.tensor_copy)(out, src).then_inc(c.s.t_act if on_act else c.s.t_dve, 1)
42	def mix_bank(c, half):
43	    return c.a.bank(BANKS["mix"][half])[0:MY_T, 0 : 4 * (E + 1)].rearrange("p (j e) -> p j e", j=4)
44	def mix_pe(c, h):
45	    c.pe.wait_ge(c.s.t_dve, 4 * h + 4)
46	    c.pe.wait_ge(c.s.t_act, 2 * h + 2)
47	    c.pe.wait_ge(c.s.q_pool, 7)
48	    for half in (0, 1):
49	        if h == 1:
50	            c.pe.wait_ge(c.s.v_dve, half + 1)
51	        elif half == 1:
52	            c.pe.wait_ge(c.s.m_dve, 4)
53	        for j in range(4):
54	            at = MY_T * (4 * half + j)
55	            m = min(128, 768 - at)
56	            for s in range(6):
57	                out = c.a.bank(BANKS["mix"][half])[0:m, (E + 1) * j : (E + 1) * (j + 1)]
58	                last = c.pe.matmul(out, c.a["dpT"][:, h, s, at : at + m], c.a["dv"][:, s, h, :], start=s == 0, stop=s == 5)
59	        last.then_inc(c.s.v_pe, 1)
60	def mix_dve(c, h):
~~~

Lines 11 and 12 of attn.py hold the r_dve 12 wait. Does lib/concourse state whether the race detector stops at the access itself, before a later read of unwritten bytes?

~~~text
$ grep -rnE '[Rr]ace detector|RaceCondition|race condition|uninitiali[sz]ed' lib/concourse
(library or docs, not printed)
~~~

The grep showed RaceCondition declared at race_detector.pyi line 41, but those lines did not show whether it is raised ahead of an unwritten-bytes check. The wait r_dve 12 at attn.py line 12 is the choice under test. With it gone, does S0 fail on dqk, and by which of the two checks?

In scores_pe, attn.py line 12 waits for r_dve 12, the three groups of four writes by which DVE fills dqk. On PE, S0 follows R2 directly, and R2 orders PE only after r_dve 4. Without line 12, S0 reads K columns 0 to 383, of which 256 to 383 come from the second group, and then columns 384 to 767, which include the third group. DVE writes these groups with nothing to order them before the PE read, so the kernel should fail with a data race.

~~~diff
--- a/src/ditxl/attn.py
+++ b/src/ditxl/attn.py
@@ -8,8 +8,6 @@
     return c.a.bank(BANKS["scores"][n % 2], 2).rearrange("p (c s) -> p c s", c=2)[:, :, 0:CHUNK]
 def scores_pe(c, n):
     h, t = divmod(n, 6)
-    if n == 0:
-        c.pe.wait_ge(c.s.r_dve, 12)
     if n >= 2:
         c.pe.wait_ge(c.s.s_exp, n - 1)
     for i in (0, 1):
~~~

The kernel should build, then the simulator should stop in S0 at attn.py line 15, the former line 17, likely with a RaceCondition between the PE read of dqk and a DVE write by qkv.turn_dve.

~~~text
tile_stack_ditxl_bertb_codegen350.py: 37 modules, 1702 lines
E   concourse.bass_interp.WorkerRaceCondition: Worker process crashed during simulation: 1 (exit code 1), 2 (exit code 1), 3 (exit code 1), 4 (exit code 1), 5 (exit code 1), 6 (exit code 1), 7 (exit code 1), 8 (exit code 1)
E   Worker 1 raised bass_rust.RaceCondition: Single-core race (core 0)
E   READ(timed_kernel/dqk_563) without proper synchronization with prior op WRITE(timed_kernel/dqk_563) which is DVE instruction #53, but this READ is only synchronized with DVE instructions through #50.
E   Prior Instruction I-1461 : DVE TensorScalarPtr out=[dt.bfloat16@timed_kernel/dqk_563_set+1792:[[3072, 72], [1, 256]]] in=[dt.bfloat16@psum_set+5632:[[8192, 72], [1, 256]], dt.float32@timed_kernel/cols_1343_set+61:[[128, 72], [1, 1]]] op0=AluOpType.add reverse0=False op1=AluOpType.bypass reverse1=False apply_transpose=False is_tensor_scalar_addr=False is_scalar_tensor_tensor=False is_tensor_tensor_scan=False negate_second_output=False  update:S[k_r_dve]++1 layer=timed_kernel
E   Current Instruction I-564 :  PE Matmult out=[dt.float32@psum_set:[[4096, 128], [1, 384]]] in=[dt.bfloat16@timed_kernel/dqk_563_set+1536:[[3072, 72], [1, 384]], dt.bfloat16@timed_kernel/dqk_563_set:[[3072, 72], [1, 128]]] start_tensor_calc=True stop_tensor_calc=True tile_size=(128, 128) tile_position=(0, 0)  layer=timed_kernel
E   Prior WRITE AP: PhysicalAccessPattern(ap=[[3072, 72], [1, 256]], offset=1792, dtype=dt.bfloat16, dynamic_ap_info=None, memref='timed_kernel/dqk_563', memsetref='timed_kernel/dqk_563_set', shape_register=None, bass_ap=None)
E   Current READ AP: PhysicalAccessPattern(ap=[[3072, 72], [1, 384]], offset=1536, dtype=dt.bfloat16, dynamic_ap_info=None, memref='timed_kernel/dqk_563', memsetref='timed_kernel/dqk_563_set', shape_register=None, bass_ap=None)
E   Shadow view of prior WRITE:463
E   Shadow view of current READ:491
E   Prior Instruction Traceback:
E     File "test_sim_stack_ditxl_bertb_codegen350.py", line 1161, in test_tile_stack_ditxl_bertb_codegen350
E       _rtest()
E     File "test_sim_stack_ditxl_bertb_codegen350.py", line 867, in test_tile_stack_ditxl_bertb_codegen350
E       _ret = tile_stack_ditxl_bertb_codegen350_kernel(tc, ins, outs)
E     File "src/main.py:7, in tile_stack_ditxl_bertb_codegen350_kernel
E       schedule__program(tc, ins, outs)
E     File "src/schedule.py:16, in schedule__program
E       ditxl_layer__run(c)
E     File "src/ditxl/layer.py:22, in ditxl_layer__run
E       ditxl_layer__dve(c)
E     File "src/ditxl/layer.py:75, in ditxl_layer__dve
E       common_order__steps(c, ditxl_layer__ATTN_DVE, table)
E     File "src/common/order.py:5, in common_order__steps
E       f(c, int(step[1:])) if step[1:] else f(c)
E     File "src/ditxl/qkv.py:55, in ditxl_qkv__turn_dve
E       last = c.dve.tensor_scalar(out, ps, bias, None, op0=ditxl_qkv__ALU.add)
E   Current Instruction Traceback:
E     File "test_sim_stack_ditxl_bertb_codegen350.py", line 1161, in test_tile_stack_ditxl_bertb_codegen350
E       _rtest()
E     File "test_sim_stack_ditxl_bertb_codegen350.py", line 867, in test_tile_stack_ditxl_bertb_codegen350
E       _ret = tile_stack_ditxl_bertb_codegen350_kernel(tc, ins, outs)
E     File "src/main.py:7, in tile_stack_ditxl_bertb_codegen350_kernel
E       schedule__program(tc, ins, outs)
E     File "src/schedule.py:16, in schedule__program
E       ditxl_layer__run(c)
E     File "src/ditxl/layer.py:20, in ditxl_layer__run
E       ditxl_layer__pe(c)
E     File "src/ditxl/layer.py:45, in ditxl_layer__pe
E       common_order__steps(c, ditxl_layer__ATTN_PE, {"N": ditxl_qkv__rows_pe, "R": ditxl_qkv__turn_pe, "S": ditxl_attn__scores_pe, "T": ditxl_attn__turn_pe, "M": ditxl_mod__second_pe, "X": ditxl_attn__mix_pe})
E     File "src/common/order.py:5, in common_order__steps
...
E     File "src/ditxl/attn.py:15, in ditxl_attn__scores_pe
E       last = c.pe.matmul(ditxl_attn__two_banks(c, n)[:, i, :], q, k, start=True, stop=True)
E   caused by RuntimeError: in instruction I-564: OpDebugInfo(OpDebugInfoData { op_name: None, tensorizer_id: None, filename: Some("tile_stack_ditxl_bertb_codegen350.py"), lineno: Some(1230), bass_funcname: Some("ditxl_attn__scores_pe"), kernel_name: Some("test_tile_stack_ditxl_bertb_codegen350:timed_kernel"), 
E   (The other workers' errors are in this exception's `raised`, and on stderr.)
1 failed
~~~

## Why

In the changed kernel, `qkv.turn_dve` fills `dqk` in three groups of four writes, each adding one to `r_dve`, and `scores_pe` waits for `r_dve` 12 before its first matmul. The kernel passed with that wait. Without it, PE had waited only for `r_dve` 4, in R2, and worker 1 raised a RaceCondition: the PE read of K columns 0 to 383 was synchronized with DVE only through instruction 50, while instruction 53 wrote columns 256 to 511. This isolates the `dqk` wait only; the bank reuse, the `t_dve` and `t_act` counts, the `r6` layout and the `n_pe` wait were not broken separately. In the versions that passed, before and after the change, PE waited for counts covering the `dqk` writes its score matmuls read; the version whose remaining count covered only the first group failed.

Read before the verdict: src/ditxl/layer.py:1-80, src/common/arena.py:1-44, src/ditxl/plan.py:1-26, src/ditxl/attn.py:1-65, src/ditxl/mod.py:1-72, src/bertb/loads.py:1-28, src/ditxl/loads.py:1-52, src/ditxl/config.py:1-25, src/ditxl/mlp.py:12-90, src/ditxl/proj.py:9-87.
